# Will this change to a Trainium2 kernel pass its check?

The kernel runs 3 model parts in a row (fnetl, yuan, dsdec) on the 8 cores of one Trainium2 chip. It is written with Tile and Bass and kept as a source tree under src/, which a build step joins into one file. The check builds it, runs it in the instruction-level simulator with the race detector on, and compares the outputs with a reference. The source before the change passes.

## The change

~~~diff
--- a/src/fnetl/stage_norm.py
+++ b/src/fnetl/stage_norm.py
@@ -12,7 +12,7 @@
             fold.start(kit, part, residual[part])
         kit.warm(s, 3, 5)
         full = [fold.receive(kit, s, part, part) for part in range(2)]
-        kit.stream.feed(16, after=(pe, full[1]))
+        kit.stream.feed(until="WO", after=(pe, full[1]))
         sums = [a.bank(6, 80), a.bank(7, 80)]
         count, rate = norm.centered(kit, full, [a.bank(0, 320), a.bank(1, 320)], sums, vec(kit, "fnetl_g_b0"))
         act.hold(nc.vector, count)
--- a/src/schedule.py
+++ b/src/schedule.py
@@ -60,16 +60,17 @@
     stage_queries.run(kit)
     send(scatter_tokens(a["QS"][:], a["GQ"][:]))
     stage_cache.turn_sequence(kit, 2)
-    stage_finish.run(kit, 0)
     stage_attend.run(kit)
     send(*(scatter_rows(a["CTX"][32 * b : 32 * b + 16, :], a["GC"][8 * b : 8 * b + 8]) for b in range(3)))
-    stage_finish.run(kit, 1)
+    stage_finish.run(kit, 0)
     stage_out.run(kit)
     y1 = a["Y1G"]
     rows = [to_root(a[f"Y1R{h}"][:40, :], y1[:], lambda r, h=h: y1[:, r, h, :]) for h in range(2)]
-    send(gather(flat(a["OS"]), a["GO"][:]), *rows)
+    send(gather(flat(a["OS"]), a["GO"][:]), rows[0])
+    stage_finish.run(kit, 1)
     dsdec_ffn.run(kit)
-    send(*(to_root(flat(a[f"FS{part}"]), a[f"IN{part}"][:], lambda r, part=part: a[f"IN{part}"][:, r, 0:192]) for part in range(2)))
+    last = [to_root(flat(a[f"FS{part}"]), a[f"IN{part}"][:], lambda r, part=part: a[f"IN{part}"][:, r, 0:192]) for part in range(2)]
+    send(rows[1], *last)
     store(kit, kit.outs[1][:, :].rearrange("(r p) (h f) -> p r h f", r=8, h=2), y1[:])
     dsdec_finish.run(kit)
     for part in range(2):
~~~

## Review

The diff moves stage_finish.run calls and splits the row sends in src/schedule.py, and replaces a feed of 16 by feed(until="WO") in stage_norm. This look reads the whole schedule to find what stands around these calls: which phases run before and after?

~~~text
$ cat -n src/schedule.py | sed -n '1,80p'
1	from concourse import mybir
2	from src.common.exchange import gather, scatter, scatter_rows, scatter_tokens, to_root
3	from src.common.kit import Kit
4	from src.dsdec import config as dsdec_config
5	from src.dsdec import loads as dsdec_loads
6	from src.dsdec import stage_attend, stage_cache, stage_enter, stage_out, stage_queries
7	from src.dsdec import stage_ffn as dsdec_ffn
8	from src.dsdec import stage_finish as dsdec_finish
9	from src.fnetl import config as fnetl_config
10	from src.fnetl import loads as fnetl_loads
11	from src.fnetl import stage_ffn, stage_norm, stage_rows
12	from src.yuan import config as yuan_config
13	from src.yuan import loads as yuan_loads
14	from src.yuan import prepare, stage_attention, stage_finish
15	from src.yuan import stage_ffn as yuan_ffn
16	from src.yuan import stage_norm as yuan_norm
17	def spec():
18	    return {**fnetl_config.SPEC, **yuan_config.SPEC, **dsdec_config.SPEC}
19	def flat(t):
20	    return t[:].rearrange("p m t -> p (m t)")
21	def run(tc, ins, outs):
22	    kit = Kit(tc, ins, outs)
23	    kit.stream.plan(fnetl_loads.plan(kit), yuan_loads.plan(kit), dsdec_loads.plan(kit))
24	    fnetl(kit)
25	    yuan(kit)
26	    dsdec(kit)
27	    assert not kit.stream.pending, kit.stream.pending[0].key
28	def gather_halves(kit, name, *more):
29	    kit.exchange.send(*(gather(flat(kit.arena[f"{name}{part}"]), kit.arena[f"IN{part}"][:]) for part in range(2)), *more)
30	def scatter_parts(kit):
31	    kit.exchange.send(*(scatter(kit.arena[f"OUT{part}"][:], kit.arena[f"IN{part}"][:]) for part in range(2)))
32	def store(kit, out, rows):
33	    for _ in kit.exchange.on_root([mybir.EngineType.SP]):
34	        kit.nc.sync.dma_start(out, rows)
35	def fnetl(kit):
36	    stage_rows.run(kit, kit.nc.scalar.partition_id())
37	    gather_halves(kit, "X1B")
38	    stage_ffn.run(kit)
39	    scatter_parts(kit)
40	    stage_norm.run(kit)
41	def yuan(kit):
42	    a, send = kit.arena, kit.exchange.send
43	    send(gather(flat(a["ZN"]), a["GZ"][:]), to_root(a["Y0R"][:80, :], a["Y0G"][:], lambda r: a["Y0G"][:, r, :]))
44	    prepare.turn_angles(kit, 0)
45	    prepare.zero_short_block(kit)
46	    stage_attention.run(kit)
47	    store(kit, kit.outs[0][:, :].rearrange("(r p) f -> p r f", r=8), a["Y0G"][:])
48	    scatter_parts(kit)
49	    yuan_norm.run(kit)
50	    gather_halves(kit, "H2T", gather(a["LNR"][:, 80:120], a["RATE"][:]))
51	    yuan_ffn.run(kit)
52	    last_rows = [gather(a["P24"][:, part].rearrange("p m t -> p (m t)"), a[f"GX{part}"][:]) for part in range(2)]
53	    rows = [scatter(a[f"OUT{part}"][:], a[f"IN{part}"][:]) for part in range(2)]
54	    send(*last_rows, *rows)
55	def dsdec(kit):
56	    nc, a, send = kit.nc, kit.arena, kit.exchange.send
57	    stage_cache.prepare_weights(kit)
58	    stage_cache.turn_sequence(kit, 1)
59	    stage_enter.run(kit)
60	    stage_queries.run(kit)
61	    send(scatter_tokens(a["QS"][:], a["GQ"][:]))
62	    stage_cache.turn_sequence(kit, 2)
63	    stage_finish.run(kit, 0)
64	    stage_attend.run(kit)
65	    send(*(scatter_rows(a["CTX"][32 * b : 32 * b + 16, :], a["GC"][8 * b : 8 * b + 8]) for b in range(3)))
66	    stage_finish.run(kit, 1)
67	    stage_out.run(kit)
68	    y1 = a["Y1G"]
69	    rows = [to_root(a[f"Y1R{h}"][:40, :], y1[:], lambda r, h=h: y1[:, r, h, :]) for h in range(2)]
70	    send(gather(flat(a["OS"]), a["GO"][:]), *rows)
71	    dsdec_ffn.run(kit)
72	    send(*(to_root(flat(a[f"FS{part}"]), a[f"IN{part}"][:], lambda r, part=part: a[f"IN{part}"][:, r, 0:192]) for part in range(2)))
73	    store(kit, kit.outs[1][:, :].rearrange("(r p) (h f) -> p r h f", r=8, h=2), y1[:])
74	    dsdec_finish.run(kit)
75	    for part in range(2):
76	        cols = slice(1024 * part, 1024 * part + 1024)
77	        nc.sync.dma_start(kit.outs[2][:, cols], a[f"Y2R{part}"][:24, :])
~~~

The printed schedule shows kit.stream.plan and kit.exchange.send; send's body was not shown. From the diff's stream.feed(until="WO"), this look asks how src/common/stream.py treats a count, until and after, and whether a load may go out before its memory is free. What does feed do when the key is far ahead?

~~~text
$ cat -n src/common/stream.py | sed -n '1,75p'
1	from collections import namedtuple
2	RING = 12
3	Load = namedtuple("Load", "key target dst src")
4	Ticket = namedtuple("Ticket", "section sem value")
5	def kilobytes(load):
6	    return load.dst.free_nbytes() / 1024
7	class Stream:
8	    def __init__(self, tc):
9	        self.nc = tc.nc
10	        self.sems = [tc.alloc_semaphore(f"stream_{i}") for i in range(RING)]
11	        self.counts = [0] * RING
12	        self.turn = 0
13	        self.section = None
14	        self.pending, self.tickets = [], {}
15	        self.side, self.side_count = tc.alloc_semaphore("stream_side"), 0
16	    def enter(self, section):
17	        self.section, self.counts, self.side_count = section, [0] * RING, 0
18	    def plan(self, *lists):
19	        for loads in lists:
20	            self.pending += loads
21	    def feed(self, size=None, *, until=None, after=None):
22	        if after:
23	            after[0].hold(self.nc.sync, after[1])
24	        if until:
25	            size = sum(map(kilobytes, self.pending[: 1 + max(i for i, x in enumerate(self.pending) if x.key == until)]))
26	        while self.pending and size >= kilobytes(self.pending[0]) - 0.01:
27	            load = self.pending.pop(0)
28	            size -= kilobytes(load)
29	            self.start(load)
30	    def aside(self, engine, loads):
31	        for load in loads:
32	            engine.dma_start(load.dst, load.src).then_inc(self.side, 16)
33	        self.side_count += 16 * len(loads)
34	        for load in loads:
35	            self.section.at(self.side, self.side_count, (load.target,))
36	            self.tickets[load.key] = [Ticket(self.section, self.side, self.side_count)]
37	    def start(self, load):
38	        engine = self.nc.sync
39	        i = self.turn % RING
40	        self.turn += 1
41	        if self.counts[i]:
42	            engine.wait_ge(self.sems[i], self.counts[i])
43	        engine.dma_start(load.dst, load.src).then_inc(self.sems[i], 16)
44	        self.counts[i] += 16
45	        self.section.at(self.sems[i], self.counts[i], (load.target,))
46	        self.tickets.setdefault(load.key, []).append(Ticket(self.section, self.sems[i], self.counts[i]))
47	    def hold(self, engine, *keys):
48	        for ticket in (t for key in keys for t in self.tickets[key]):
49	            if ticket.section is self.section:
50	                engine.wait_ge(ticket.sem, ticket.value)
~~~

Lines 24-29 of src/common/stream.py show that until takes the last pending load of that key and sends each load up to it; no line there checks that the destination is free. From that key "WO" in the diff, this look asks which files name WO, and where every feed and hold stands: do several plan entries bear it?

~~~text
$ grep -rnE '"WO"|stream\.feed|stream\.hold|\bfeed\(|"WO' src
src/common/stream.py:21:    def feed(self, size=None, *, until=None, after=None):
src/common/constants.py:44:    nc, dve, a, hold = kit.nc, kit.dve, kit.arena, kit.stream.hold
src/common/constants.py:53:    kit.stream.hold(nc.tensor, "VECR")
src/common/plan.py:73:    "WO": ("B", 24576, (128, 2, 2048), bf),
src/common/plan.py:110:    "WO3": ("H", 4096, (128, 2, 2048), bf),
src/fnetl/stage_rows.py:14:        kit.stream.feed(until="WD1")
src/fnetl/stage_ffn.py:83:        kit.stream.feed(until="WV", after=(pe, 3))
src/fnetl/dft.py:7:    nc, a, pe, act, dve, hold = kit.nc, kit.arena, kit.pe, kit.act, kit.dve, kit.stream.hold
src/fnetl/stage_norm.py:15:        kit.stream.feed(16, after=(pe, full[1]))
src/dsdec/stage_enter.py:17:        kit.stream.feed(32.5, after=(pe, pe.n))
src/dsdec/stage_out.py:24:                ins = nc.tensor.matmul(out[:, m, :], a["WO3"][:, head, cols(m)], a["MX3"][:, head, :], start=head == 0, stop=head == 1)
src/dsdec/stage_out.py:29:        s.ends(pe, *a.get("CB", "GC", "GCT", "WUV", "WO3", "MX3"))
src/dsdec/stage_attend.py:99:        kit.stream.feed(until="WD3", after=(pe, pe.n))
src/dsdec/loads.py:24:    out += [Load("WO3", a["WO3"], a["WO3"][:, h, :], src[128 * h : 128 * h + 128, :]) for h in range(2)]
src/yuan/stage_ffn.py:30:                kit.stream.feed(until="WO3", after=(pe, pe.tick(ins)))
src/yuan/stage_ffn.py:51:        kit.stream.feed(10.8, after=(pe, full))
src/yuan/stage_ffn.py:74:        kit.stream.hold(nc.tensor, "WDN")
src/yuan/stage_attention.py:10:        kit.stream.feed(until="WU", after=(pe, 2))
src/yuan/stage_attention.py:16:                    ins = nc.tensor.matmul(out, a["WO"][:, h, cols(m)], a["MIX"][:, h, :], start=h == 0, stop=h == 1)
src/yuan/stage_attention.py:22:        s.ends(pe, *a.get("AB", "QK", "V", "P", "PTT", "MIX", "WO", "CB"))
src/yuan/prepare.py:17:                kit.stream.hold(nc.scalar, place)
src/yuan/loads.py:17:    wo, src = kit.arena["WO"], kit.ins["yuan_w_o"]
src/yuan/loads.py:18:    out += [Load("WO", wo, wo[:, h, :], src[128 * h : 128 * h + 128, :]) for h in range(2)]
~~~

The grep shows key "WO" at src/yuan/loads.py:18 as two loads into region B at offset 24576 (src/common/plan.py:73); the next feed in the schedule's order uses until="WU" (src/yuan/stage_attention.py:10). This look asks what the Yuan load list orders ahead of and behind WO, and so which loads the new feed sends.

~~~text
$ cat -n src/yuan/loads.py | sed -n '1,45p'
1	from src.common import layout
2	from src.common.stream import Load
3	from src.yuan.config import HID
4	def angles(kit):
5	    out, csn = [], kit.arena["CSN"]
6	    for c, name in enumerate(("yuan_cos", "yuan_sin")):
7	        src = kit.ins[name]
8	        for half in (slice(0, 64), slice(64, 128)):
9	            out.append(Load("CSN", csn, csn[:120, c, 0:2, half], src[0:240, :].rearrange("(i p) e -> p i e", i=2)))
10	            out.append(Load("CSN", csn, csn[:80, c, 2, half], src[240:320, :]))
11	    return out
12	def plan(kit):
13	    out = []
14	    for place, name in (("WK", "yuan_w_k"), ("WQ", "yuan_w_q"), ("WV", "yuan_w_v")):
15	        out += layout.load(kit, place, name)
16	    out += angles(kit)
17	    wo, src = kit.arena["WO"], kit.ins["yuan_w_o"]
18	    out += [Load("WO", wo, wo[:, h, :], src[128 * h : 128 * h + 128, :]) for h in range(2)]
19	    gate, up = layout.load(kit, "WG", "yuan_w_gate", 4), layout.load(kit, "WU", "yuan_w_up", 4)
20	    for pair in zip(gate, up):
21	        out += pair
22	    wd, src = kit.arena["WDN"], kit.ins["yuan_w_down"]
23	    out += [Load("WDN", wd, wd[:, k, :], src[128 * k : 128 * k + 128, :]) for k in range(5)]
24	    return out + [Load("WDN", wd, wd[at : at + HID - 640, 5, :], src[640:HID, :]) for at in (0, 64)]
~~~

This look asks which other tensors share region B, with which offsets and sizes.

~~~text
$ cat -n src/common/plan.py | sed -n '1,80p'
1	from concourse import mybir
2	bf, f32 = mybir.dt.bfloat16, mybir.dt.float32
3	REGIONS = {
4	    "K": 7552,
5	    "A": 44032,
6	    "B": 32768,
7	    "C": 24576,
8	    "D": 16384,
9	    "F": 27648,
10	    "H": 12288,
11	    "OUT": 10240,
12	    "IN": 10240,
13	    "W1": 2560,
14	    "W2": 6144,
15	    "W6": 4864,
16	    "W7": 1280,
17	    "W8": 1280,
18	    "W9": 1664,
19	    "W11": 4096,
20	    "W12": 768,
21	    "W13": 2304,
22	}
23	PLACES = {
24	    "CB": ("K", 0, (128, 640), bf),
25	    "ONES_B": ("K", 1280, (128, 128), bf),
26	    "IDF": ("K", 1536, (128, 128), f32),
27	    "VECB": ("K", 2048, (128, 108), bf),
28	    "YGA": ("K", 2272, (128, 16), f32),
29	    "EPS": ("K", 2336, (128, 1), f32),
30	    "TURN3": ("K", 2368, (128, 2), bf),
31	    "COS2": ("K", 2400, (128, 320), bf),
32	    "SIN2": ("K", 3040, (128, 320), bf),
33	    "M3": ("K", 3680, (128, 128), bf),
34	    "STAT": ("K", 4064, (128, 64), f32),
35	    "LNR": ("K", 4320, (128, 160), f32),
36	    "GCR": ("K", 4960, (3, 512), bf),
37	    "QP": ("K", 5984, (128, 5, 3, 32), bf),
38	    "MASK": ("K", 7488, (128, 1), f32),
39	    "ZERO": ("K", 6976, (128, 256), bf),
40	    "X": ("A", 0, (128, 5, 1024), bf),
41	    "CD": ("A", 10240, (128, 8, 1024), bf),
42	    "SD": ("A", 26624, (128, 8, 1024), bf),
43	    "CT": ("C", 0, (128, 2, 640), bf),
44	    "X1R": ("C", 0, (128, 8, 80), f32),
45	    "CTT": ("C", 2560, (128, 5, 160), bf),
46	    "PT": ("C", 4160, (128, 8, 2, 80), bf),
47	    "XO": ("C", 6720, (128, 1024), bf),
48	    "TABF": ("C", 8768, (128, 512), f32),
49	    "VECR": ("C", 10816, (128, 128), bf),
50	    "CSN": ("C", 11584, (128, 2, 3, 128), bf),
51	    "Y0R": ("C", 13120, (128, 1024), bf),
52	    "H1": ("C", 15360, (128, 4, 640), bf),
53	    "WU1": ("D", 0, (128, 8, 512), bf),
54	    "WD1": ("D", 8192, (128, 4, 1024), bf),
55	    "FOLD": ("H", 0, (128, 4, 256), bf),
56	    "VS": ("W1", 0, (128, 8, 80), f32),
57	    "CV": ("W2", 0, (128, 8, 80), f32),
58	    "SQ": ("W2", 2560, (128, 8, 80), bf),
59	    "X1B0": ("W2", 3840, (128, 4, 80), bf),
60	    "X1B1": ("W2", 4480, (128, 4, 80), bf),
61	    "VB": ("W7", 0, (128, 8, 80), bf),
62	    "Y0T": ("W8", 0, (128, 8, 80), bf),
63	    "Y0G": ("F", 0, (80, 8, 1024), bf),
64	    "OUT0": ("OUT", 0, (128, 8, 320), bf),
65	    "OUT1": ("OUT", 5120, (128, 8, 320), bf),
66	    "IN0": ("IN", 0, (128, 8, 320), bf),
67	    "IN1": ("IN", 5120, (128, 8, 320), bf),
68	    "WG": ("A", 0, (128, 16, 688), bf),
69	    "WU": ("A", 22016, (128, 16, 688), bf),
70	    "WQ": ("B", 0, (128, 16, 256), bf),
71	    "WK": ("B", 8192, (128, 16, 256), bf),
72	    "WV": ("B", 16384, (128, 16, 256), bf),
73	    "WO": ("B", 24576, (128, 2, 2048), bf),
74	    "WDN": ("C", 0, (128, 6, 2048), bf),
75	    "ZN": ("W12", 0, (128, 8, 40), bf),
76	    "GZ": ("IN", 0, (128, 8, 320), bf),
77	    "GZC": ("IN", 5120, (128, 8, 320), bf),
78	    "PTT": ("D", 0, (128, 2, 3, 320), bf),
79	    "V": ("D", 3840, (128, 3, 256), bf),
80	    "P": ("D", 5376, (128, 2, 3, 320), bf),
~~~

Lines 13-21 of src/yuan/loads.py put CSN and two WO loads ahead of the first WG, so until="WO" stops before any WG; src/common/plan.py put WG in region A at 0 and WO in B at 24576. From the later feed the grep showed in src/yuan/stage_attention.py, does the delayed first WG load go out there, and does that section declare its tile?

~~~text
$ cat -n src/yuan/stage_attention.py | sed -n '1,60p'
1	from src.common import evacuate
2	from src.common.layout import cols
3	from src.yuan import attend
4	from src.yuan.config import KD, ROWS
5	def run(kit):
6	    nc, a, pe, act, dve = kit.nc, kit.arena, kit.pe, kit.act, kit.dve
7	    with kit.section("yuan_attention") as s:
8	        kit.warm(s, 7, 5)
9	        mixed = attend.run(kit, s)
10	        kit.stream.feed(until="WU", after=(pe, 2))
11	        act.hold(nc.tensor, mixed)
12	        def product(blocks, outs):
13	            ends = []
14	            for m, out in zip(blocks, outs):
15	                for h in range(2):
16	                    ins = nc.tensor.matmul(out, a["WO"][:, h, cols(m)], a["MIX"][:, h, :], start=h == 0, stop=h == 1)
17	                ends.append(ins)
18	            return ends
19	        evacuate.by_receiver(kit, s, KD, (4, 7, 0, 1, 5, 6), product, per_part=8, tokens=ROWS)
20	        s.last()
21	        s.ends(kit.pool, *a.get("GZ", "GZC"))
22	        s.ends(pe, *a.get("AB", "QK", "V", "P", "PTT", "MIX", "WO", "CB"))
23	        s.ends(act, *a.get("QK", "V", "P", "PTT", "MIX", "STAT"))
24	        s.ends(dve, *a.get("AB", "COS2", "SIN2", "V", "P", "PTT", "STAT"))
25	        s.ends_all(pe, act, dve)
~~~

Line 10 of src/yuan/stage_attention.py feeds up to the last WU, so the delayed WG goes out there inside yuan_attention; that section's ends lists name no WG. Open are the moved finish halves and the row sends. From stage_finish.run in the diff: which tiles, banks and weights does each half read and write?

~~~text
$ cat -n src/yuan/stage_finish.py | sed -n '1,60p'
1	from concourse import mybir
2	from src.common import fold
3	from src.yuan.config import KZ, ROWS
4	ADD = mybir.AluOpType.add
5	def run(kit, part):
6	    nc, a, pe, act, dve = kit.nc, kit.arena, kit.pe, kit.act, kit.dve
7	    with kit.section(f"yuan_finish{part}") as s:
8	        y, rows_out = a[f"Y1T{part}"], a[f"Y1R{part}"]
9	        pe.hold(nc.vector, fold.receive(kit, s, part, part, first=True))
10	        bank = a.bank(part, 320).rearrange("p (m t) -> p m t", m=KZ)
11	        n = dve.tick(nc.vector.tensor_tensor(y[:], bank, a["X2"][:, KZ * part : KZ * part + KZ, :], ADD))
12	        dve.hold(nc.tensor, n)
13	        rows = a.bank(2 + part, 1024, rows=ROWS, dtype=mybir.dt.bfloat16)
14	        for j in range(KZ):
15	            ins = nc.tensor.transpose(rows[:, 128 * j : 128 * j + 128], y[:, j, :], a["CB"][:, :128])
16	        pe.hold(nc.scalar, pe.tick(ins))
17	        act.tick(nc.scalar.copy(rows_out[:ROWS, :], rows))
18	        s.ends(act, rows_out)
19	        s.last()
20	        s.ends(pe, y, a["CB"])
21	        s.ends(dve, y, a["X2"])
22	        s.ends_all(pe, act, dve)
~~~

From the diff, rows[1] now shares a send with the FS parts, and store and dsdec_finish follow. This look asks where the memory of Y1G, Y1R0, Y1R1, FS0 and the context tiles lies in src/common/plan.py beyond line 80.

~~~text
$ cat -n src/common/plan.py | sed -n '80,159p'
80	    "P": ("D", 5376, (128, 2, 3, 320), bf),
81	    "QK": ("D", 9216, (128, 4, 320), bf),
82	    "AB": ("D", 11776, (128, 2, 2, 320), bf),
83	    "MIX": ("D", 14336, (128, 2, 320), bf),
84	    "X2": ("W1", 0, (128, 16, 40), f32),
85	    "GT": ("W2", 0, (128, 2, 2, 320), bf),
86	    "RATE": ("W7", 0, (128, 8, 40), f32),
87	    "SQ2": ("W2", 2560, (128, 16, 40), bf),
88	    "H2T0": ("W2", 3840, (128, 8, 40), bf),
89	    "H2T1": ("W2", 4480, (128, 8, 40), bf),
90	    "HID": ("W6", 0, (128, 6, 320), bf),
91	    "SG": ("W9", 0, (128, 2, 320), bf),
92	    "Y1T0": ("W8", 0, (128, 8, 40), bf),
93	    "Y1T1": ("W8", 640, (128, 8, 40), bf),
94	    "Y1G": ("B", 0, (40, 8, 2, 1024), bf),
95	    "Y1R0": ("W11", 0, (128, 1024), bf),
96	    "Y1R1": ("W11", 2048, (128, 1024), bf),
97	    "XM": ("W11", 0, (128, 16, 24), bf),
98	    "P24": ("W7", 0, (128, 2, 8, 24), bf),
99	    "WG3": ("A", 0, (128, 16, 684), bf),
100	    "WU3": ("A", 21888, (128, 16, 684), bf),
101	    "LATT": ("B", 0, (128, 4, 3, 1024), bf),
102	    "ROTT": ("B", 24576, (128, 3, 1024), bf),
103	    "WQ3": ("D", 0, (128, 16, 384), bf),
104	    "WKV": ("D", 12288, (128, 16, 72), bf),
105	    "LAT": ("F", 0, (128, 3, 8, 512), bf),
106	    "ROT": ("F", 24576, (128, 3, 8, 64), bf),
107	    "WUK": ("H", 0, (128, 4, 256), bf),
108	    "WUV": ("H", 2048, (128, 4, 256), bf),
109	    "WUKT": ("B", 30720, (128, 2, 512), bf),
110	    "WO3": ("H", 4096, (128, 2, 2048), bf),
111	    "GX0": ("W2", 0, (128, 8, 192), bf),
112	    "GX1": ("W2", 3072, (128, 8, 192), bf),
113	    "X3T": ("W12", 0, (128, 16, 24), bf),
114	    "GO": ("OUT", 0, (128, 8, 384), bf),
115	    "X4": ("W1", 0, (128, 16, 24), f32),
116	    "DR": ("W2", 0, (128, 576), f32),
117	    "SQ3": ("W2", 2560, (128, 16, 24), bf),
118	    "H3T": ("W2", 3840, (128, 16, 24), bf),
119	    "PR": ("W6", 0, (128, 1040), bf),
120	    "PRT": ("W6", 2080, (128, 9, 96), bf),
121	    "CTX": ("W6", 3808, (128, 512), bf),
122	    "OS": ("W7", 0, (128, 16, 24), bf),
123	    "Y2T": ("W8", 0, (128, 16, 24), bf),
124	    "SG3": ("W9", 0, (128, 6, 24), bf),
125	    "GT3": ("W2", 0, (128, 2, 6, 24), f32),
126	    "FS0": ("W9", 576, (128, 8, 24), bf),
127	    "FS1": ("W9", 960, (128, 8, 24), bf),
128	    "HID3": ("W9", 1344, (128, 6, 24), bf),
129	    "Y2R0": ("W11", 0, (128, 1024), bf),
130	    "Y2R1": ("W11", 2048, (128, 1024), bf),
131	    "QS": ("OUT", 0, (24, 1224), bf),
132	    "GQ": ("OUT", 2464, (24, 1224), bf),
133	    "KT": ("W13", 0, (128, 3), bf),
134	    "GC": ("OUT", 6144, (24, 2, 512), bf),
135	    "GCT": ("W13", 1152, (128, 2, 4, 24), bf),
136	    "QB": ("W13", 1920, (128, 4, 24), bf),
137	    "MX3": ("W13", 2112, (128, 2, 24), bf),
138	    "LNT": ("W13", 2208, (128, 5, 3), bf),
139	    "PD": ("W13", 2240, (128, 3), bf),
140	    "LNB": ("D", 14592, (128, 512), bf),
141	}
~~~

Lines 9-21 of src/yuan/stage_finish.py read X2 and write Y1T and Y1R. The table puts X2 and X4 at byte 0 of W1, Y1R0 and XM at byte 0 of W11 with Y1R1 at 2048, and Y1T0 and Y2T at byte 0 of W8 with Y1T1 at 640. Both halves now run later; this look asks where each of these is read or written, and who calls fold.receive, hence whether finish1 lost X2 to X4.

~~~text
$ grep -rnE '"X4"|"XM"|"X2"|"Y2T"|"Y1T|Y1R|def receive|fold\.receive|exchange\.[a-z_]+\(' src
src/schedule.py:29:    kit.exchange.send(*(gather(flat(kit.arena[f"{name}{part}"]), kit.arena[f"IN{part}"][:]) for part in range(2)), *more)
src/schedule.py:31:    kit.exchange.send(*(scatter(kit.arena[f"OUT{part}"][:], kit.arena[f"IN{part}"][:]) for part in range(2)))
src/schedule.py:33:    for _ in kit.exchange.on_root([mybir.EngineType.SP]):
src/schedule.py:69:    rows = [to_root(a[f"Y1R{h}"][:40, :], y1[:], lambda r, h=h: y1[:, r, h, :]) for h in range(2)]
src/common/plan.py:84:    "X2": ("W1", 0, (128, 16, 40), f32),
src/common/plan.py:92:    "Y1T0": ("W8", 0, (128, 8, 40), bf),
src/common/plan.py:93:    "Y1T1": ("W8", 640, (128, 8, 40), bf),
src/common/plan.py:95:    "Y1R0": ("W11", 0, (128, 1024), bf),
src/common/plan.py:96:    "Y1R1": ("W11", 2048, (128, 1024), bf),
src/common/plan.py:97:    "XM": ("W11", 0, (128, 16, 24), bf),
src/common/plan.py:115:    "X4": ("W1", 0, (128, 16, 24), f32),
src/common/plan.py:123:    "Y2T": ("W8", 0, (128, 16, 24), bf),
src/common/fold.py:7:def receive(kit, s, part, bank, *, first=False):
src/fnetl/stage_norm.py:14:        full = [fold.receive(kit, s, part, part) for part in range(2)]
src/dsdec/stage_ffn.py:33:                dve.tick(nc.vector.tensor_copy(a["X4"][:], x4))
src/dsdec/stage_ffn.py:64:        s.ends(dve, *a.get("X4", "H3T", "LNR", "VECB", "SG3", "GT3", "HID3"))
src/dsdec/stage_finish.py:13:            n = dve.tick(nc.vector.tensor_tensor(a["Y2T"][:, m, :], total.rearrange("p (m t) -> p m t", m=KD // 2), a["X4"][:, m, :], ADD))
src/dsdec/stage_finish.py:17:                ins = nc.tensor.transpose(rows[:, 128 * j : 128 * j + 128], a["Y2T"][:, 8 * part + j, :], a["CB"][:, :128])
src/dsdec/stage_finish.py:22:        s.ends(pe, *a.get("IN0", "IN1", "CB", "Y2T"))
src/dsdec/stage_finish.py:23:        s.ends(dve, *a.get("X4", "Y2T"))
src/yuan/stage_ffn.py:64:                nc.tensor.matmul(out[:, T - 24 :], a["CB"][:, :128], a["XM"][:, m, :], start=False, stop=True)
src/yuan/stage_ffn.py:78:        s.ends(pe, *a.get("HID", "WDN", "XM", "CB"))
src/yuan/stage_finish.py:8:        y, rows_out = a[f"Y1T{part}"], a[f"Y1R{part}"]
src/yuan/stage_finish.py:9:        pe.hold(nc.vector, fold.receive(kit, s, part, part, first=True))
src/yuan/stage_finish.py:11:        n = dve.tick(nc.vector.tensor_tensor(y[:], bank, a["X2"][:, KZ * part : KZ * part + KZ, :], ADD))
src/yuan/stage_finish.py:21:        s.ends(dve, y, a["X2"])
src/yuan/stage_norm.py:17:            full = fold.receive(kit, s, part, part)
src/yuan/stage_norm.py:25:            dve.tick(nc.vector.tensor_copy(a["X2"][:, m, :], bank))
src/yuan/stage_norm.py:33:        late = a["X2"][:, :, LATE:]
src/yuan/stage_norm.py:34:        dve.tick(nc.vector.tensor_scalar_mul(a["XM"][:], late, a["MASK"][:]))
src/yuan/stage_norm.py:36:        dve.tick(nc.vector.tensor_tensor(late, late, a["XM"][:], ALU.subtract))
src/yuan/stage_norm.py:40:        s.ends(dve, *a.get("XM", "MASK", "X2", "VECB"))
~~~

The grep shows X4 written in src/dsdec/stage_ffn.py:33 only, and XM named in src/yuan/stage_norm.py and src/yuan/stage_ffn.py, so finish1, placed ahead of dsdec_ffn, keeps X2. Open is the exchange from the import at src/schedule.py:2: how do send and on_root order rows[1], the FS parts, the store and later writes?

~~~text
$ cat -n src/common/exchange.py | sed -n '1,80p'
1	from typing import NamedTuple
2	from concourse import mybir
3	from concourse.libnrt import PhysicalAddress, get_dma_mask_from_physical, logical_to_physical_core_id
4	CORES = [list(range(8))]
5	ARMS = 128
6	class Part(NamedTuple):
7	    src: object
8	    dst: object
9	    form: dict
10	    slot: object = None
11	def gather(src, dst):
12	    return Part(src, dst, dict(repeat="R p f -> S p R f"))
13	def scatter(src, dst):
14	    return Part(src, dst, dict(rearrange="R p S f -> S p R f"))
15	def scatter_tokens(src, dst):
16	    return Part(src, dst, dict(rearrange="R (S b) c -> S (b R) c"))
17	def scatter_rows(src, dst):
18	    return Part(src, dst, dict(rearrange="R (S h) c -> S R h c"))
19	def to_root(src, dst, slot):
20	    return Part(src, dst, {}, slot)
21	class Exchange:
22	    def __init__(self, tc):
23	        self.tc = tc
24	    def send(self, *parts):
25	        outs = [part.dst for part in parts]
26	        with self.tc.collective(replica_groups=CORES, shared_outs=outs, sems=len(outs)) as cc:
27	            waits = []
28	            for part, arrived in zip(parts, cc.sems):
29	                if part.slot:
30	                    self._to_root(cc, arrived, part)
31	                else:
32	                    waits.append((part, arrived, cc.remote_dma_broadcast_einops(part.dst, part.src, remote_sem=arrived, **part.form)))
33	            for part, arrived, step in waits:
34	                cc.wait_inc(arrived, step, acquire=[part.dst])
35	        self.tc.no_sync_barrier()
36	    def _to_root(self, cc, arrived, part):
37	        for arm in self.tc.SwitchCoreId([mybir.EngineType.Pool], n=ARMS):
38	            rank, root = place_of(arm)
39	            engines = get_dma_mask_from_physical(int(arm), root.phys)
40	            cc.remote_dma(part.slot(rank), part.src, remote_sem=arrived, pid=root.pnc, routing_id=root.rid, dma_engine_mask=engines)
41	            if rank == 0:
42	                cc.wait_inc(arrived, sum(masks_to_root(arm)), acquire=[part.dst])
43	    def on_root(self, engines):
44	        for arm in self.tc.SwitchCoreId(engines, n=ARMS):
45	            if place_of(arm)[0] == 0:
46	                yield arm
47	def place_of(arm):
48	    rank = arm.logical % 8
49	    return rank, PhysicalAddress.from_phys(logical_to_physical_core_id(arm.logical - rank, arm.node_id_4))
50	def masks_to_root(arm):
51	    cores = [logical_to_physical_core_id(arm.logical + r, arm.node_id_4) for r in range(8)]
52	    return [get_dma_mask_from_physical(core, int(arm)).bit_count() for core in cores]
~~~

Lines 24-42 of src/common/exchange.py open one collective per send, with one of cc.sems per part; for a to_root part only the branch of rank 0 calls wait_inc, and no line there waits until the sent source is free. Y2R1 shares Y1R1's bytes, and Y1G is now an output of two collectives. This look asks where the library defines collective, remote_dma and shared_outs, to see what guards source and destination.

~~~text
$ grep -rnE 'shared_outs|def remote_dma\b|def collective|local_sem|def wait_inc|def no_sync_barrier' lib/concourse
(library or docs, not printed)
~~~

The grep showed lib/concourse/open_sends.py:2, part of a note on the reset of the DMA descriptor rings, and lib/concourse/tile_rust.pyi:672, 695, 824 and 828; it showed no collective body for tc. This look reads the notes at 824 onward in tile_rust.pyi: does the closing no_sync_barrier, or Tile's dependency, keep a source such as Y1R1 from overwrite until its send ends?

~~~text
$ cat -n lib/concourse/tile_rust.pyi | sed -n '780,850p'
(library or docs, not printed)
~~~

The lines read in tile_rust.pyi did not show whether Tile holds Y1R1 until its send ends. That stays open, as do the body of fold.receive and the banks of stage_attend and stage_out. Does the check on the changed kernel show any of these three firing?

## Verdict

1. The change feeds fnetl_norm until "WO" in place of 16, moves finish0 behind attend and finish1 behind stage_out, and sends Y1R1 with the FS parts.
2. Feed: src/yuan/loads.py:16-21 orders CSN, WO, then WG. src/common/stream.py:25 stops at the last WO, so WO still goes out in fnetl_norm, ahead of its reader at src/yuan/stage_attention.py:16. Any WG left over goes out at line 10 of that file, later than before. Load order and ring turns stay. Closed.
3. X2 shares W1 with X4; X4 is written at src/dsdec/stage_ffn.py:33, behind finish1. XM shares W11 with Y1R0, but outside the table in src/common/plan.py src names it only in Yuan's norm and ffn. Y2T shares W8 with Y1T and is written in dsdec_finish. Closed.
4. IN0 and IN1 are next overwritten by the last send, behind both halves. Each send opens a collective of its own, with one of cc.sems per part (src/common/exchange.py:26); whether sends share semaphores was not read. Closed for the bytes of IN0 and IN1.
5. Y1G arrives in two collectives, at different h slots; the branch of rank 0 calls wait_inc for each (line 42), and the store follows the second. Likely safe.
6. Weighs most: Y2R1 overwrites Y1R1 soon after its send, where ranks other than 0 show no wait. Tile likely orders the overwrite behind the send, but the decisive code was not read, so this is open.
7. Also open: fold.receive and the PSUM banks of attend and out; each section likely releases its banks with ends_all. The likely outcome is a pass.

Forecast: passes.

## The check

~~~text
tile_stack_fnetl_yuan_dsdec.py: 41 modules, 1822 lines
Relative error of output 0 in the simulator: 2.731e-03
Relative error of output 1 in the simulator: 6.372e-03
Relative error of output 2 in the simulator: 7.368e-03
1 passed
~~~

## What the pass rests on

The run passed with all three outputs in tolerance, so none of the three open points fired there; why is not shown. Line 16 of src/yuan/stage_attention.py reads WO, and that file shows no stream.hold. From section.at in src/common/stream.py:45, this look asks where at and section are defined and whether src holds WO.

~~~text
$ grep -rnE 'def at\(|def section|def ends|def last|class Section|hold\(nc\.tensor, \*?"|\bhold\(.*"W|\.tickets' src
src/common/section.py:1:class Section:
src/common/section.py:13:    def ends(self, line, *tensors):
src/common/section.py:15:    def ends_all(self, *lines):
src/common/section.py:18:    def at(self, sem, value, tensors):
src/common/section.py:20:    def last(self):
src/common/kit.py:18:    def section(self, name):
src/common/stream.py:14:        self.pending, self.tickets = [], {}
src/common/stream.py:36:            self.tickets[load.key] = [Ticket(self.section, self.side, self.side_count)]
src/common/stream.py:46:        self.tickets.setdefault(load.key, []).append(Ticket(self.section, self.sems[i], self.counts[i]))
src/common/stream.py:48:        for ticket in (t for key in keys for t in self.tickets[key]):
src/common/constants.py:53:    kit.stream.hold(nc.tensor, "VECR")
src/fnetl/dft.py:10:    hold(nc.tensor, "CT0", "CT1")
src/fnetl/dft.py:47:    hold(nc.tensor, "XO")
src/yuan/stage_ffn.py:67:        def last_rows(part):
src/yuan/stage_ffn.py:74:        kit.stream.hold(nc.tensor, "WDN")
~~~

The grep places at, ends and last in src/common/section.py and shows holds by literal key on VECR, CT0, CT1, XO and WDN, none on WO. This look asks what at and ends do: does registering a load's count make a reader inside the same section wait, or does it speak to what follows the section?

~~~text
$ cat -n src/common/section.py | sed -n '1,30p'
1	class Section:
2	    def __init__(self, kit, name):
3	        self.kit, self.done = kit, {}
4	        self.guard = kit.tc.tile_critical(name=name, done=self.done)
5	    def __enter__(self):
6	        for line in self.kit.lines:
7	            line.n = 0
8	        self.kit.arena.touched.clear()
9	        self.kit.arena.used.clear()
10	        self.kit.stream.enter(self)
11	        self.guard.__enter__()
12	        return self
13	    def ends(self, line, *tensors):
14	        self.at(line.sem, line.n, tensors)
15	    def ends_all(self, *lines):
16	        for line in lines:
17	            self.ends(line, *(self.kit.arena.banks[i] for i in sorted(self.kit.arena.touched)))
18	    def at(self, sem, value, tensors):
19	        self.done.setdefault((sem, value), []).extend(t[:] for t in tensors)
20	    def last(self):
21	        for line in self.kit.lines:
22	            if line.n:
23	                line.chain()
24	                line.tick(line.engine.nop())
25	                self.at(line.sem, line.n, ())
26	    def __exit__(self, *exc):
27	        listed = {t.name for tensors in self.done.values() for t in tensors}
28	        missing = {name for name in self.kit.arena.used if self.kit.arena.placed[name].name not in listed}
29	        assert exc[0] or not missing, f"done= leaves out {sorted(missing)}: the section would drain"
30	        for line in self.kit.lines:
~~~

In src/yuan/stage_attention.py:8-10 attend.run follows kit.warm, and the feed then makes the sync engine wait on pe count 2. This look opens src/yuan/attend.py to ask how much stands on the tensor engine between count 2 and the WO matmul.

~~~text
$ cat -n src/yuan/attend.py | sed -n '1,75p'
1	from concourse import mybir
2	from src.common.constants import CAUSAL
3	from src.yuan.config import T, TT
4	from src.yuan.project import Projection, keys, queries
5	ACTF, ALU, AX = mybir.ActivationFunctionType, mybir.AluOpType, mybir.AxisListType
6	SCORES = ((4, 5, 6), (7, 0, 1))
7	TURNED, MIXED = (5, 6), (2, 3)
8	STARTS = (0, 320, 520)
9	class Head:
10	    def __init__(self, kit, head):
11	        self.kit, self.head = kit, head
12	        stat = kit.arena["STAT"][:, 16 + 16 * head : 32 + 16 * head]
13	        self.low, self.total, self.rate = (stat[:, 3 * j : 3 * j + 3] for j in range(3))
14	        self.scored, self.found, self.raised, self.scaled = [], [], [], []
15	    def weights(self, i):
16	        first, rows = TT[i]
17	        return self.kit.arena["P"][:rows, self.head, i, : first + rows]
18	    def score(self):
19	        kit, nc, a = self.kit, self.kit.nc, self.kit.arena
20	        k, q, ident = keys(kit, self.head), queries(kit, self.head), a["CB"]
21	        for i, (first, rows) in enumerate(TT):
22	            s = a.bank(SCORES[self.head][i], first + rows, rows=rows)
23	            nc.tensor.matmul(s, q[:, first : first + rows], k[:, : first + rows], start=True, stop=False)
24	            causal = ident[:rows, CAUSAL : CAUSAL + rows]
25	            ins = nc.tensor.matmul(s[:, first : first + rows], ident[:rows, :rows], causal, start=False, stop=True)
26	            self.scored.append(kit.pe.tick(ins))
27	    def maxima(self):
28	        kit, nc = self.kit, self.kit.nc
29	        for i, (first, rows) in enumerate(TT):
30	            kit.pe.hold(nc.vector, self.scored[i])
31	            s = kit.arena.bank(SCORES[self.head][i], first + rows, rows=rows)
32	            self.found.append(kit.dve.tick(nc.vector.tensor_reduce(self.low[:rows, i : i + 1], s, AX.X, ALU.max, negate=True)))
33	    def exponentials(self):
34	        kit, nc = self.kit, self.kit.nc
35	        for i, (first, rows) in enumerate(TT):
36	            kit.dve.hold(nc.scalar, self.found[i])
37	            s = kit.arena.bank(SCORES[self.head][i], first + rows, rows=rows)
38	            ins = nc.scalar.activation(
39	                self.weights(i), s, ACTF.Exp, bias=self.low[:rows, i : i + 1], accum_out=self.total[:rows, i : i + 1]
40	            )
41	            self.raised.append(kit.act.tick(ins))
42	    def normalise(self):
43	        kit, nc = self.kit, self.kit.nc
44	        for i, (_, rows) in enumerate(TT):
45	            kit.act.hold(nc.vector, self.raised[i])
46	            kit.dve.tick(nc.vector.reciprocal(self.rate[:rows, i : i + 1], self.total[:rows, i : i + 1]))
47	        for i, (_, rows) in enumerate(TT):
48	            kit.dve.hold(nc.vector, kit.dve.n - 2 + i if i == 0 else kit.dve.n)
49	            w = self.weights(i)
50	            self.scaled.append(kit.dve.tick(nc.vector.tensor_scalar_mul(w, w, self.rate[:rows, i : i + 1])))
51	    def turn(self):
52	        kit, nc, a = self.kit, self.kit.nc, self.kit.arena
53	        flat = a.bank(TURNED[self.head], 600, dtype=mybir.dt.bfloat16)
54	        for i, (first, rows) in enumerate(TT):
55	            kit.dve.hold(nc.tensor, self.scaled[i])
56	            for j in range(i + 1):
57	                at, cols = STARTS[j] + first - TT[j][0], TT[j][1]
58	                block = a["P"][:rows, self.head, i, TT[j][0] : TT[j][0] + cols]
59	                ins = nc.tensor.transpose(flat[:cols, at : at + rows], block, a["CB"][:rows, :rows])
60	        return kit.pe.tick(ins)
61	    def turned_leave(self, full, line, engine):
62	        kit, a = self.kit, self.kit.arena
63	        copy = kit.nc.scalar.copy if line is kit.act else kit.nc.vector.tensor_copy
64	        flat = a.bank(TURNED[self.head], 600, dtype=mybir.dt.bfloat16)
65	        kit.pe.hold(engine, full)
66	        for j, (first, rows) in enumerate(TT):
67	            ins = copy(a["PTT"][:rows, self.head, j, : T - first], flat[:rows, STARTS[j] : STARTS[j] + T - first])
68	        return line.tick(ins)
69	    def mix(self):
70	        a, out = self.kit.arena, self.kit.arena.bank(MIXED[self.head], T)
71	        for j, (first, rows) in enumerate(TT):
72	            v = a["V"][:rows, j, 128 * self.head : 128 * self.head + 128]
73	            ins = self.kit.nc.tensor.matmul(out[:, first:], v, a["PTT"][:rows, self.head, j, : T - first], start=j == 0, stop=j == 2)
74	        return self.kit.pe.tick(ins)
75	def run(kit, s):
~~~

The grep places section at src/common/kit.py:18, which with src/common/section.py forms each section. This look asks what kit.section builds around a section: is it a tile_critical body, in which only explicit waits order one engine against another?

~~~text
$ cat -n src/common/kit.py | sed -n '1,45p'
1	from src.common.arena import Arena
2	from src.common.exchange import Exchange
3	from src.common.lines import Line
4	from src.common.section import Section
5	from src.common.stream import Stream
6	class Kit:
7	    def __init__(self, tc, ins, outs):
8	        self.tc, self.nc, self.ins, self.outs = tc, tc.nc, ins, outs
9	        nc = tc.nc
10	        self.pe = Line(tc, nc.tensor, "pe")
11	        self.act = Line(tc, nc.scalar, "act")
12	        self.dve = Line(tc, nc.vector, "dve")
13	        self.pool = Line(tc, nc.gpsimd, "pool")
14	        self.lines = (self.pe, self.act, self.dve, self.pool)
15	        self.arena = Arena(nc)
16	        self.stream = Stream(tc)
17	        self.exchange = Exchange(tc)
18	    def section(self, name):
19	        return Section(self, name)
20	    def warm(self, s, bank, microseconds):
21	        nc, zero = self.nc, self.arena["ZERO"]
22	        for _ in range(round(microseconds / 0.11)):
23	            ins = nc.tensor.matmul(self.arena.bank(bank, 256), zero[:, :128], zero[:], start=True, stop=True)
24	        self.pe.tick(ins)
25	        s.ends(self.pe, zero)
~~~

The lines of src/common/kit.py, with src/common/section.py:4, show each section as a tile_critical body with engine lines as explicit holds; those of src/yuan/attend.py show a softmax chain but not its own run or any elapsed time. With WO left out of fnetl_norm's feed, does the race detector or the byte check report the WO read at src/yuan/stage_attention.py:16?

The new until="WO" keeps both WO loads in fnetl_norm, an earlier tile_critical section than yuan_attention, where the tensor engine reads WO at src/yuan/stage_attention.py:16. src/common/stream.py:45 enters each load's count and target in the section's done dict, which src/common/section.py:4 passes to tile_critical. With until="CSN" the WO loads go out at line 10 of src/yuan/stage_attention.py instead, in the section of their reader. Line 11 holds for act and no stream.hold on WO exists, so the matmuls should be unordered against the load.

~~~diff
--- a/src/fnetl/stage_norm.py
+++ b/src/fnetl/stage_norm.py
@@ -12,7 +12,7 @@
             fold.start(kit, part, residual[part])
         kit.warm(s, 3, 5)
         full = [fold.receive(kit, s, part, part) for part in range(2)]
-        kit.stream.feed(until="WO", after=(pe, full[1]))
+        kit.stream.feed(until="CSN", after=(pe, full[1]))
         sums = [a.bank(6, 80), a.bank(7, 80)]
         count, rate = norm.centered(kit, full, [a.bank(0, 320), a.bank(1, 320)], sums, vec(kit, "fnetl_g_b0"))
         act.hold(nc.vector, count)
~~~

Likely a data race: the build should succeed, and the race detector should report a RaceCondition between the DMA write of WO and the matmul read at src/yuan/stage_attention.py:16. If the load lands late, the byte check should report uninitialized bytes.

~~~text
tile_stack_fnetl_yuan_dsdec.py: 41 modules, 1822 lines
E   concourse.bass_interp.WorkerRaceCondition: Worker process crashed during simulation: 1 (exit code 1), 2 (exit code 1), 3 (exit code 1), 4 (exit code 1), 5 (exit code 1), 6 (exit code 1), 7 (exit code 1), 8 (exit code 1)
E   Worker 1 raised bass_rust.RaceCondition: Single-core race (core 0)
E   READ(timed_kernel/WO_106) without proper synchronization with prior op WRITE(timed_kernel/WO_106) that updates stream_6 to 48, but this READ only waited on stream_6 >= 32. The prior op is SDMA packets on HWDGE queue of SP (qSPDynamicHW) engines 0,1,2,3,4,5,6,7,8,9,10,11,12,13,14,15 (#31 on engine 0).
E   Prior Instruction I-1557 :  SP DMACopy wait:S[stream_6]>=32 out=[dt.bfloat16@timed_kernel/WO_106_set:[[4096, 128], [1, 2048]]] in=[dt.bfloat16@yuan_w_o_set:[[2048, 128], [1, 2048]]] queue=qSPDynamicHW mode=Copy oob_is_err=True cce_op=AluOpType.bypass single_packet=False ant_dge_precooked=True  update:S[stream_6]+=16 layer=timed_kernel
E   Current Instruction I-1568 :  PE Matmult wait:S[line_act]>=72 out=[dt.float32@bank4_set:[[512, 128], [1, 320]]] in=[dt.bfloat16@timed_kernel/MIX_1544_set:[[640, 128], [1, 320]], dt.bfloat16@timed_kernel/WO_106_set:[[4096, 128], [1, 128]]] start_tensor_calc=True stop_tensor_calc=False tile_size=(128, 128) tile_position=(0, 0)  layer=timed_kernel
E   Prior WRITE AP: PhysicalAccessPattern(ap=[[4096, 128], [1, 2048]], offset=0, dtype=dt.bfloat16, dynamic_ap_info=None, memref='timed_kernel/WO_106', memsetref='timed_kernel/WO_106_set', shape_register=None, bass_ap=None)
E   Current READ AP: PhysicalAccessPattern(ap=[[4096, 128], [1, 128]], offset=0, dtype=dt.bfloat16, dynamic_ap_info=None, memref='timed_kernel/WO_106', memsetref='timed_kernel/WO_106_set', shape_register=None, bass_ap=None)
E   Shadow view of prior WRITE:722
E   Shadow view of current READ:831
E   Prior Instruction Traceback:
E     File "test_sim_stack_fnetl_yuan_dsdec.py", line 1161, in test_tile_stack_fnetl_yuan_dsdec
E       _rtest()
E     File "test_sim_stack_fnetl_yuan_dsdec.py", line 867, in test_tile_stack_fnetl_yuan_dsdec
E       _ret = tile_stack_fnetl_yuan_dsdec_kernel(tc, ins, outs)
E     File "src/main.py:5, in tile_stack_fnetl_yuan_dsdec_kernel
E       schedule__run(tc, ins, outs)
E     File "src/schedule.py:25, in schedule__run
E       schedule__yuan(kit)
E     File "src/schedule.py:46, in schedule__yuan
E       yuan_stage_attention__run(kit)
E     File "src/yuan/stage_attention.py:10, in yuan_stage_attention__run
E       kit.stream.feed(until="WU", after=(pe, 2))
E     File "src/common/stream.py:29, in feed
E       self.start(load)
E     File "src/common/stream.py:43, in start
E       engine.dma_start(load.dst, load.src).then_inc(self.sems[i], 16)
E   Current Instruction Traceback:
E     File "test_sim_stack_fnetl_yuan_dsdec.py", line 1161, in test_tile_stack_fnetl_yuan_dsdec
E       _rtest()
E     File "test_sim_stack_fnetl_yuan_dsdec.py", line 867, in test_tile_stack_fnetl_yuan_dsdec
E       _ret = tile_stack_fnetl_yuan_dsdec_kernel(tc, ins, outs)
E     File "src/main.py:5, in tile_stack_fnetl_yuan_dsdec_kernel
E       schedule__run(tc, ins, outs)
E     File "src/schedule.py:25, in schedule__run
E       schedule__yuan(kit)
E     File "src/schedule.py:46, in schedule__yuan
E       yuan_stage_attention__run(kit)
E     File "src/yuan/stage_attention.py:19, in yuan_stage_attention__run
E       common_evacuate__by_receiver(kit, s, yuan_config__KD, (4, 7, 0, 1, 5, 6), product, per_part=8, tokens=yuan_config__ROWS)
E     File "src/common/evacuate.py:12, in common_evacuate__by_receiver
...
E     File "src/yuan/stage_attention.py:16, in product
E       ins = nc.tensor.matmul(out, a["WO"][:, h, common_layout__cols(m)], a["MIX"][:, h, :], start=h == 0, stop=h == 1)
E   caused by RuntimeError: in instruction I-1568: OpDebugInfo(OpDebugInfoData { op_name: None, tensorizer_id: None, filename: Some("tile_stack_fnetl_yuan_dsdec.py"), lineno: Some(1581), bass_funcname: Some("yuan_stage_attention__run.<locals>.product"), kernel_name: Some("test_tile_stack_fnetl_yuan_dsdec:timed_kernel"), 
E   (The other workers' errors are in this exception's `raised`, and on stderr.)
1 failed
~~~

## Why

In src/fnetl/stage_norm.py, `until="WO"` sends both WO loads in section fnetl_norm, since src/common/stream.py:25 counts up to the last pending WO. The matmul at src/yuan/stage_attention.py:16 reads WO in the later section yuan_attention, and that file shows no `stream.hold`. With `until="CSN"`, the one line changed from the version that passed, the WO loads went out at line 10 of that file, and the run ended in a RaceCondition: the read had waited on stream_6 >= 32, while the load raises it to 48. The runs do not isolate the moved stage_finish halves, the later send of Y1R1 or the PSUM banks; the pass covers them together.

In these runs, WO loads sent in an earlier section than their reader's held, and the same loads sent in the reader's own section, without a hold on their count, raced.

Read before the verdict: src/schedule.py:1-80, src/common/stream.py:1-75, src/yuan/loads.py:1-45, src/common/plan.py:1-80, src/yuan/stage_attention.py:1-60, src/yuan/stage_finish.py:1-60, src/common/plan.py:80-159, src/common/exchange.py:1-80, lib/concourse/tile_rust.pyi:780-850.
